# Will this change to a Trainium2 kernel pass its check?

The kernel runs 4 model parts in a row (lintf, samvit, mingru, tinystar) on the 8 cores of one Trainium2 chip. It is written with Tile and Bass and kept as a source tree under src/, which a build step joins into one file. The check builds it, runs it in the instruction-level simulator with the race detector on, and compares the outputs with a reference. The source before the change passes.

## The change

~~~diff
--- a/src/lintf/mlp.py
+++ b/src/lintf/mlp.py
@@ -27,6 +27,7 @@
     p.act.engine.preload_act_table(FN.Gelu_apprx_tanh)
     spin(p, 4, 6)
     h2 = norm(p, x1)
+    p.stream.through("s.own", after=h2[0])
     hid = up_gelu(p, t("l.hid"), t("l.h2T"), t("l.up"), t("l.cols"), C.BIAS_UP, (0, 1, 2, 3), h2, [p.stream.mark("l.up0", "l.up1", "l.up2", "l.up3")] * 4)
     steps = [(t("l.hid")[:, j, :], t("l.down")[:, j, :], hid[j], p.stream.mark(f"l.down{j // 8}")) for j in range(16)]
     m = chain(p, bank.ap, [bias_row(p, t("l.rows"), C.ROW_DOWN, ALL, 128)] + steps, bank.free, part="next")
--- a/src/mingru/mlp.py
+++ b/src/mingru/mlp.py
@@ -22,6 +22,7 @@
     xn = p.dve.after(m).scalar_tensor_tensor(t("m.xn2"), residual(p), root[:rows, :], t("m.gm"), ALU.mult, ALU.mult)
     (m,) = turn(p, t("m.xn2"), (0,), (FOUR,), xn)
     h2 = p.dve.after(m).tensor_copy(t("m.h2T"), bf16(p.bank[0])[:, 0 : 4 * rows].rearrange("p (k r) -> p k r", k=4))
+    p.stream.through("t.wv", after=h2)
     hid = []
     for c, (gb, ub) in enumerate(RING):
         for b, w in ((gb, t("m.gate")), (ub, t("m.up"))):
--- a/src/samvit/attend.py
+++ b/src/samvit/attend.py
@@ -47,6 +47,7 @@
     v = chain(p, vb.ap[:, 0:384], rows_by(t("s.hT"), t("s.wv"), slice(0, 384)) + [bias_row(p, t("s.rows"), C.ROW_V, slice(0, 384), 128)])
     v = p.dve.after(v).tensor_copy(t("s.v"), vb.ap[:, 0:384].rearrange("p (h f) -> p h f", h=6))
     vb.free = v
+    p.stream.through("t.kn", after=q)
     return [q, k], v
 def stage(p, side):
     return project(p, norm(p, side))
--- a/src/samvit/mlp.py
+++ b/src/samvit/mlp.py
@@ -44,6 +44,7 @@
     x1 = projected(p, heads)
     spin(p, 4, 6)
     h2, xh = norm(p, x1)
+    p.stream.through("m.wo", after=h2[0])
     hid = up_gelu(p, t("s.hid"), t("s.h2T"), t("s.up"), t("s.cols"), C.BIAS_UP, (0, 1, 6, 7), h2, [p.stream.mark("s.up0", "s.up1", "s.up2")] * 3)
     for c, out in enumerate(halves(p, PARTIAL)):
         steps = [bias_row(p, t("s.half"), C.ROW_DOWN, C.COLS[c], 128)]
--- a/src/schedule.py
+++ b/src/schedule.py
@@ -45,18 +45,18 @@
             nc.gpsimd.remote_dma_hostgen_rebase()
             k, mine = l_attend.stage(p)
             states = exchange.gather(p, "states", t("l.states"), t("l.mine").rearrange("p j f -> p (j f)"), mine)
-            p.stream.through("s.own", after=states.here)
+            p.stream.through("l.down1", after=states.here)
             y = l_mlp.stage(p, l_mix.stage(p, k, states))
             warm.spin(p, 0, 10)
             rows = exchange.swap(p, "rows", t("l.pair")[:, 0, :], t("l.pair")[:, 1, :], y)
-            p.stream.through("t.kn", after=rows.here)
+            p.stream.through("s.up2", after=rows.here)
         with p.section("samvit"):
             s_attend.prepare(p)
             qk, v = s_attend.stage(p, side)
             m_windows.prepare(p)
             mT = s_scores.stage(p, qk, v)
             heads = exchange.swap(p, "heads", t("s.other"), t("s.mT").rearrange("p j r -> p (j r)"), mT)
-            p.stream.through("m.wo", after=heads.here)
+            p.stream.through("s.down1", after=heads.here)
             s_mlp.early(p, mT)
             part = s_mlp.stage(p, heads)
             halves = exchange.scatter(p, "halves", t("s.halves"), t("s.part"), part, "R (m S j) c -> S (R m j) c", m=4, j=4)
@@ -67,29 +67,31 @@
             piece, y1 = m_windows.stage(p, None)
             pieces = exchange.gather(p, "pieces", t("m.pieces"), t("m.piece").rearrange("p k r -> p (k r)"), piece)
             p.stream.through("m.up", after=pieces.here)
-            exchange.to_first(p, "outs", [(p.gathered["y0"], t("l.pair")[:, 1, :]), (p.gathered["y1"], t("m.y1"))], y1)
             warm.spin(p, 1, 9)
             g = m_scan.stage(p, pieces)
             trail = exchange.scatter(p, "trail", t("m.gT"), t("m.g"), g)
-            p.stream.through("t.down", after=trail.here)
+            p.stream.through("m.down", after=trail.here)
             m_mlp.early(p)
             warm.spin(p, 1, 6)
             m_mlp.stage(p, trail)
+            exchange.to_first(p, "outs", [(p.gathered["y0"], t("l.pair")[:, 1, :]), (p.gathered["y1"], t("m.y1"))], y1)
         with p.section("tinystar"):
             t_query.prepare(p)
+            p.stream.through("t.vn")
             q, kv = t_query.stage(p)
+            exchange.gather(p, "y2", p.gathered["y2"], t("m.y2"), None)
             mT = t_attend.stage(p, q, *kv)
             h2 = t_mlp.project(p, mT)
             h2s = exchange.gather(p, "h2s", t("t.h2s"), t("t.h2T").rearrange("p k r -> p (k r)"), h2)
+            warm.spin(p, 6, 8)
             p.stream.hold(h2s.here)
         with tc.If(core == 0):
             outputs.by_rank(p, p.outs[0], p.gathered["y0"])
             outputs.by_fours(p, p.outs[1], p.gathered["y1"], 0, 16, 0)
+            outputs.by_fours(p, p.outs[2], p.gathered["y2"], 7, 3, 0)
+            outputs.by_fours(p, p.outs[2], p.gathered["y2"], 0, 7, 3)
         with p.section("tinystar_mlp"):
             shares = exchange.scatter(p, "shares", t("t.shares"), t("t.part"), t_mlp.stage(p, h2s), "R p (S c) -> S p R c")
-            exchange.gather(p, "y2", p.gathered["y2"], t("m.y2"), None)
             exchange.gather(p, "all", t("t.all"), t("t.y"), t_total.stage(p, shares))
-        outputs.by_fours(p, p.outs[2], p.gathered["y2"], 7, 3, 0)
-        outputs.by_fours(p, p.outs[2], p.gathered["y2"], 0, 7, 3)
         nc.scalar.dma_start(out=p.outs[3], in_=t("t.all").rearrange("p s c -> p (s c)"))
 
--- a/src/tinystar/attend.py
+++ b/src/tinystar/attend.py
@@ -38,7 +38,7 @@
         n = 128 if j < 5 else 65
         for s in range(C.PER_GROUP):
             b, rows = C.PER_GROUP * g + s, slice(C.PAD * s, C.PAD * s + C.PAD)
-            lane = p.pe.after(m, v if j == 5 else None, p.bank[MIX].free)
+            lane = p.pe.after(m, p.stream.mark("t.vn"), v if j == 5 else None, p.bank[MIX].free)
             last = j == 5 and s == 3
             r = (lane if last else lane.quiet).matmul(out[rows, :], t("t.prT")[:n, g, j, rows], t("t.vn")[:n, b, j, :], start=j == 0, stop=j == 5)
     return r
--- a/src/tinystar/query.py
+++ b/src/tinystar/query.py
@@ -33,6 +33,7 @@
     m, src = turned(p, t("t.xn")[:, 0:512], REPEATED, 0, xn)
     hT = affine(p, t("t.hT"), src, C.TILES_A, C.GAIN_A, C.BIAS_A, [m, p.cols_t])
     p.bank[0].free = hT
+    p.stream.through("t.down", after=hT)
     q, qb = None, p.bank[1]
     for j in range(6):
         q = chain(p, qb.ap[:, j * B : j * B + B], cols_by(t("t.hT"), t("t.wq"), slice(j * 128, j * 128 + 128)), hT)
--- a/src/tinystar/total.py
+++ b/src/tinystar/total.py
@@ -1,6 +1,8 @@
-from src.common.isa import ALU, X
+from src.common.mm import chain
+from src.tinystar import config as C
 def stage(p, shares):
-    t = p.t
-    m = p.dve.after(shares.there).tensor_reduce(t("t.sum"), t("t.shares").rearrange("p r c -> p c r"), X, ALU.add)
-    return p.dve.after(m).tensor_copy(t("t.y"), t("t.sum"))
+    t, n, bank = p.t, C.TOTAL, p.bank[0]
+    out = bank.ap[:n, 0:n]
+    m = chain(p, out, [(t("ident")[:n, :n], t("t.shares")[:, r, :]) for r in range(8)], [shares.there, bank.free])
+    return p.dve.after(m).tensor_copy(t("t.y"), out)
 
~~~

## Review

The diff retargets and adds p.stream.through calls and adds one wait through p.stream.mark, at src/tinystar/attend.py line 41. The diff edits the schedule, src/schedule.py: in what order do the streams, exchanges and sections stand before the change, and where is the stream object made or imported?

~~~text
$ cat -n src/schedule.py | sed -n '1,80p'
1	from contextlib import ExitStack
2	from src.common import consts, exchange, outputs, slots, warm
3	from src.common.program import Program
4	from src.lintf import attend as l_attend
5	from src.lintf import loads as l_loads
6	from src.lintf import mix as l_mix
7	from src.lintf import mlp as l_mlp
8	from src.lintf import plan as l_plan
9	from src.mingru import loads as m_loads
10	from src.mingru import mlp as m_mlp
11	from src.mingru import plan as m_plan
12	from src.mingru import scan as m_scan
13	from src.mingru import windows as m_windows
14	from src.samvit import attend as s_attend
15	from src.samvit import loads as s_loads
16	from src.samvit import mlp as s_mlp
17	from src.samvit import plan as s_plan
18	from src.samvit import scores as s_scores
19	from src.tinystar import attend as t_attend
20	from src.tinystar import keys as t_keys
21	from src.tinystar import loads as t_loads
22	from src.tinystar import mlp as t_mlp
23	from src.tinystar import plan as t_plan
24	from src.tinystar import query as t_query
25	from src.tinystar import total as t_total
26	PLAN = [*consts.PLAN, *slots.PLAN, *l_plan.PLAN, *s_plan.PLAN, *m_plan.PLAN, *t_plan.PLAN]
27	def fill(p, core):
28	    first, second = s_loads.batches(p, core)
29	    m_own, m_late = m_loads.batches(p)
30	    vec, kn, vn, t_first, t_late = t_loads.batches(p, core)
31	    for batches in (first, [kn], second, m_own, m_late, [vec], t_first, [vn], t_late):
32	        p.stream.add(batches)
33	def run(tc, ins, outs):
34	    with ExitStack() as stack, tc.manual_schedule():
35	        p = Program(tc, ins, outs, PLAN, stack)
36	        t, nc = p.t, p.nc
37	        p.stream.add(l_loads.batches(p))
38	        side = nc.vector.snap(nc.vector.partition_id() // 4)
39	        p.gathered = slots.gathered(p)
40	        with p.section("lintf"):
41	            p.stream.through("l.up0")
42	            core = nc.sync.partition_id()
43	            fill(p, core)
44	            consts.make(p)
45	            nc.gpsimd.remote_dma_hostgen_rebase()
46	            k, mine = l_attend.stage(p)
47	            states = exchange.gather(p, "states", t("l.states"), t("l.mine").rearrange("p j f -> p (j f)"), mine)
48	            p.stream.through("s.own", after=states.here)
49	            y = l_mlp.stage(p, l_mix.stage(p, k, states))
50	            warm.spin(p, 0, 10)
51	            rows = exchange.swap(p, "rows", t("l.pair")[:, 0, :], t("l.pair")[:, 1, :], y)
52	            p.stream.through("t.kn", after=rows.here)
53	        with p.section("samvit"):
54	            s_attend.prepare(p)
55	            qk, v = s_attend.stage(p, side)
56	            m_windows.prepare(p)
57	            mT = s_scores.stage(p, qk, v)
58	            heads = exchange.swap(p, "heads", t("s.other"), t("s.mT").rearrange("p j r -> p (j r)"), mT)
59	            p.stream.through("m.wo", after=heads.here)
60	            s_mlp.early(p, mT)
61	            part = s_mlp.stage(p, heads)
62	            halves = exchange.scatter(p, "halves", t("s.halves"), t("s.part"), part, "R (m S j) c -> S (R m j) c", m=4, j=4)
63	            p.stream.through("m.gate", after=halves.here)
64	        with p.section("mingru"):
65	            m_scan.prepare(p)
66	            t_keys.turn(p, range(0, 12), (4, 5, 6, 7), t_keys.double(p))
67	            piece, y1 = m_windows.stage(p, None)
68	            pieces = exchange.gather(p, "pieces", t("m.pieces"), t("m.piece").rearrange("p k r -> p (k r)"), piece)
69	            p.stream.through("m.up", after=pieces.here)
70	            exchange.to_first(p, "outs", [(p.gathered["y0"], t("l.pair")[:, 1, :]), (p.gathered["y1"], t("m.y1"))], y1)
71	            warm.spin(p, 1, 9)
72	            g = m_scan.stage(p, pieces)
73	            trail = exchange.scatter(p, "trail", t("m.gT"), t("m.g"), g)
74	            p.stream.through("t.down", after=trail.here)
75	            m_mlp.early(p)
76	            warm.spin(p, 1, 6)
77	            m_mlp.stage(p, trail)
78	        with p.section("tinystar"):
79	            t_query.prepare(p)
80	            q, kv = t_query.stage(p)
~~~

The order is shown: line 37 adds the lintf batches, fill at lines 27-32 adds the others in the order first, kn, second, m_own, m_late, vec, t_first, vn, t_late, and Program from src/common/program.py holds p.stream; where the class is defined was not shown. The calls use the names through, mark and hold, so src/common/stream.py is the natural file to open: what do they do to queues, waits and counts?

~~~text
$ cat -n src/common/stream.py | sed -n '1,70p'
1	from src.common.lanes import Mark
2	RING = 24
3	class Batch:
4	    def __init__(self, name, loads, queue="sync"):
5	        self.name, self.loads, self.queue = name, loads, queue
6	class Stream:
7	    def __init__(self, program):
8	        self.nc = program.nc
9	        self.ring = [program.tc.alloc_semaphore(f"load{i}") for i in range(RING)]
10	        self.order, self.issued = [], 0
11	        self.begin()
12	    def begin(self):
13	        self.count, self.live, self.done = [0] * RING, {}, []
14	    def add(self, batches):
15	        self.order += batches
16	    def through(self, name, after=None):
17	        self.hold(after)
18	        while True:
19	            batch = self.order.pop(0)
20	            self.issue(batch)
21	            if batch.name == name:
22	                return
23	    def hold(self, mark):
24	        if mark is not None:
25	            self.nc.sync.wait_ge(mark.sem, mark.count)
26	    def issue(self, batch):
27	        slot = self.issued % RING
28	        self.issued += 1
29	        engine = getattr(self.nc, batch.queue)
30	        if self.count[slot]:
31	            engine.wait_ge(self.ring[slot], self.count[slot])
32	        for dst, src in batch.loads:
33	            engine.dma_start(out=dst, in_=src).then_inc(self.ring[slot], 16)
34	        self.count[slot] += 16 * len(batch.loads)
35	        mark = self.live[batch.name] = Mark(self.ring[slot], self.count[slot])
36	        self.done += [(mark, dst) for dst, _ in batch.loads]
37	        return mark
38	    def move(self, dst, src, ready):
39	        self.nc.scalar.wait_ge(ready.sem, ready.count)
40	        mark = self.issue(Batch("move", [(dst, src)], "scalar"))
41	        self.done.append((mark, src))
42	        return mark
43	    def mark(self, *names):
44	        return [self.live.get(n) for n in names]
45	    def finish(self, done):
46	        for mark, ap in self.done:
47	            t = ap.tensor
48	            done.setdefault((mark.sem, mark.count), []).append(t[tuple(slice(None) for _ in t.shape)])
~~~

src/common/stream.py lines 16-44 show that through issues batches in list order, each on the queue that its batch names (line 29), that hold blocks nc.sync, that lines 30-31 wait on the old count of a reused ring slot, and that mark gives None for a name that is not live. Line 13 resets count and live. Program, imported at src/schedule.py line 3, decides when begin and finish run; what does a section boundary wait for and clear?

~~~text
$ cat -n src/common/program.py | sed -n '1,80p'
1	from contextlib import contextmanager
2	from src.common.arena import Arena
3	from src.common.lanes import EPOCH, Lane
4	from src.common.stream import Stream
5	class Bank:
6	    def __init__(self, ap):
7	        self.ap, self.free = ap, None
8	class Program:
9	    def __init__(self, tc, ins, outs, plan, stack):
10	        self.tc, self.nc = tc, tc.nc
11	        nc = tc.nc
12	        self.ins = {k: v[tuple(slice(None) for _ in v.shape)] for k, v in ins.items()}
13	        self.outs = [v[:, :] for v in outs]
14	        engines = dict(pe=nc.tensor, act=nc.scalar, dve=nc.vector, pool=nc.gpsimd)
15	        self.lanes = {k: Lane(k, e, tc.alloc_semaphore("lane_" + k)) for k, e in engines.items()}
16	        self.pe, self.act, self.dve, self.pool = (self.lanes[k] for k in engines)
17	        self.arena = Arena(tc, plan, stack)
18	        self.pairs = self.arena.pairs
19	        self.bank = [Bank(self.pairs[i // 2][:, i % 2, :]) for i in range(8)]
20	        self.stream = Stream(self)
21	        self.entered = False
22	    def t(self, name):
23	        return self.arena.ap(name)
24	    @contextmanager
25	    def section(self, name):
26	        done = {}
27	        EPOCH[0] += 1
28	        with self.tc.tile_critical(name=name, done=done):
29	            for lane in self.lanes.values():
30	                lane.begin()
31	            for bank in self.bank:
32	                bank.free = None
33	            self.stream.begin()
34	            self.finished, self.foreign = {}, []
35	            yield
36	            self.stream.finish(done)
37	            for sem, count, ap in self.foreign:
38	                done.setdefault((sem, count), []).append(whole(ap))
39	            for lane in self.lanes.values():
40	                assert lane.covered, f"{name}: the last instructions of {lane.name} raise nothing"
41	                if lane.count:
42	                    late = [whole(a) for n, a in lane.touched.items() if n not in self.finished]
43	                    done.setdefault((lane.sem, lane.count), []).extend(late)
44	            for tensor, mark in self.finished.values():
45	                done.setdefault((mark.sem, mark.count), []).append(tensor)
46	    def finish(self, ap, mark):
47	        self.finished[ap.tensor.name] = (whole(ap), mark)
48	def whole(ap):
49	    t = ap.tensor
50	    return t[tuple(slice(None) for _ in t.shape)]
~~~

src/common/program.py lines 28-36 show that begin runs inside each tile_critical and that finish hands its loads over through done. A load moved into tinystar therefore relies on a mark for readers in that section. The diff moves t.vn and the batches to t.down there, so which batches, tiles and marks carry these names in src/tinystar, and which readers lack a mark?

~~~text
$ grep -rnE 'Batch\(|stream\.|t\("t\.(vn|wo|up|down|wv|kn|vec|half|rows|cols|shares|wq|wk)"\)|cols_t' src/tinystar
src/tinystar/query.py:11:    p.cols_t = columns(p, t("t.cols"), parts, 7, None, p.act)
src/tinystar/query.py:18:    four = p.t("t.cols")[:, tiles : tiles + 24].rearrange("p (k v) -> p k v", v=4)
src/tinystar/query.py:29:    t, cols = p.t, p.t("t.cols")
src/tinystar/query.py:34:    hT = affine(p, t("t.hT"), src, C.TILES_A, C.GAIN_A, C.BIAS_A, [m, p.cols_t])
src/tinystar/query.py:38:        q = chain(p, qb.ap[:, j * B : j * B + B], cols_by(t("t.hT"), t("t.wq"), slice(j * 128, j * 128 + 128)), hT)
src/tinystar/query.py:53:    t, rows = p.t, p.t("t.rows")
src/tinystar/query.py:55:    wk = t("t.wk").rearrange("p k a e -> p k (a e)")
src/tinystar/query.py:57:    v = chain(p, vb.ap[:B, 0:64], rows_by(t("t.hT"), t("t.wv"), slice(0, 64)) + [bias_row(p, rows, C.ROW_V, slice(0, 64), B)])
src/tinystar/query.py:61:    return k, p.stream.move(t("t.vn")[64:65, :, 5, :], t("t.vnew"), v)
src/tinystar/total.py:4:    m = p.dve.after(shares.there).tensor_reduce(t("t.sum"), t("t.shares").rearrange("p r c -> p c r"), X, ALU.add)
src/tinystar/mlp.py:12:        x1 = chain(p, out, rows_by(t("t.mT"), t("t.wo"), C.COLS[c]), [mT, p.stream.mark("t.wo")], part="next")
src/tinystar/mlp.py:17:    p.dve.tensor_scalar(t("t.eighth"), t("t.rows")[0:2, :], 0.125, None, ALU.mult)
src/tinystar/mlp.py:25:    hid = up_gelu(p, t("t.hid"), x, t("t.up"), t("t.cols"), C.BIAS_UP, (0, 1, 2), h2s.there, [p.stream.mark("t.up")] * 3, per_bank=1)
src/tinystar/mlp.py:28:        steps = [(t("t.sel"), t("t.x1")[:, C.COLS[c]]), bias_row(p, t("t.eighth"), C.ROW_DOWN, C.COLS[c], C.TOTAL)] + [(t("t.hid")[:, j, :], t("t.down")[:, j, C.COLS[c]], hid[j], p.stream.mark("t.down")) for j in range(3)]
src/tinystar/loads.py:25:    plain = lambda name, src: Batch("t." + name, [(t("t." + name), i(src).rearrange("(k p) n -> p k n", p=128))])
src/tinystar/loads.py:29:        Batch("t.vec", wide_loads([i(n) for n in C.WIDE], t("t.wide")) + tall_loads([i(n) for n in C.TALL], t("t.tall")) + [
src/tinystar/loads.py:30:            (t("t.rows")[0:1, :], row("b_o")),
src/tinystar/loads.py:31:            (t("t.rows")[1:2, :], row("b_down")),
src/tinystar/loads.py:32:            (t("t.rows")[2:3, 0:64], row("b_k")),
src/tinystar/loads.py:33:            (t("t.rows")[2:3, 64:128], row("b_k")),
src/tinystar/loads.py:34:            (t("t.rows")[3:4, 0:64], row("b_v")),
src/tinystar/loads.py:37:        Batch("t.kn", cache(p, core, "k", t("t.kn"))),
src/tinystar/loads.py:38:        Batch("t.vn", cache(p, core, "v", t("t.vn"))),
src/tinystar/loads.py:40:    wk = [pair for a in range(2) for pair in split(t("t.wk")[:, :, a, :], "w_k")]
src/tinystar/loads.py:41:    first = [Batch("t.wq", split(t("t.wq"), "w_q")), Batch("t.wk", wk), Batch("t.wv", split(t("t.wv"), "w_v"))]
src/tinystar/loads.py:42:    return *own, first, [plain("wo", "w_o"), Batch("t.up", [(t("t.up"), tiled(i("w_up")))]), plain("down", "w_down")]
src/tinystar/attend.py:43:            r = (lane if last else lane.quiet).matmul(out[rows, :], t("t.prT")[:n, g, j, rows], t("t.vn")[:n, b, j, :], start=j == 0, stop=j == 5)
src/tinystar/residual.py:10:        steps = [(t("ident")[:B, :B], t("m.y2")[:B, C.CHUNKS[c]]), bias_row(p, t("t.rows"), C.ROW_O, C.COLS[c], B)]
src/tinystar/keys.py:9:            src = t("t.kn")[:, b, 2 * i : 2 * i + 2, :].rearrange("p j e -> p (j e)")
src/tinystar/keys.py:15:    return p.dve.tensor_copy(t("t.kn")[64:128, :, 5, :], t("t.kn")[0:64, :, 5, :])
~~~

src/tinystar/mlp.py line 12 has a mark for t.wo, and lines 25 and 28 carry marks for t.up and t.down. src/tinystar/loads.py line 42 puts those three last, after t.vn. But src/tinystar/query.py line 61 also writes t.vn[64:65, :, 5, :] through stream.move. What does that move wait for, and which engine and ring slot carry it relative to the t.vn load?

~~~text
$ cat -n src/tinystar/query.py | sed -n '8,62p'
8	def prepare(p):
9	    t, pool = p.t, p.pool
10	    parts = [(t("t.wide"), JOINED), (t("t.wide"), SIX), (t("t.tall"), [slice(0, 128)])]
11	    p.cols_t = columns(p, t("t.cols"), parts, 7, None, p.act)
12	    pool.tensor_copy(t("t.swap")[:, 0:64], t("ident")[:, 64:128])
13	    pool.tensor_copy(t("t.swap")[:, 64:128], t("ident")[:, 0:64])
14	    pool.tensor_copy(t("t.sel"), t("t.pick"))
15	    p.act.engine.preload_act_table(FN.Exp)
16	    p.zeros = [pool.memset(t("t.qq"), 0.0), pool.memset(t("t.pr")[:, :, 1, 320:384], 0.0)]
17	def affine(p, out, src, tiles, gain, bias, mark):
18	    four = p.t("t.cols")[:, tiles : tiles + 24].rearrange("p (k v) -> p k v", v=4)
19	    column = lambda v: four[:, :, v : v + 1].to_broadcast([128, 6, B])
20	    m = p.dve.after(mark).tensor_tensor(p.t("t.hf"), src, column(gain), ALU.mult)
21	    return p.dve.after(m).tensor_tensor(out, p.t("t.hf"), column(bias), ALU.add)
22	def turned(p, xn, tiles, bank, mark):
23	    dst = bf16(p.bank[bank])[:, 0 : 6 * B]
24	    for n, s in enumerate(tiles):
25	        lane = p.pe.after(mark, p.bank[bank].free)
26	        m = (lane if n == 5 else lane.quiet).transpose(dst[:, n * B : n * B + B], xn[:, s], p.t("ident")[:B, :B])
27	    return m, dst.rearrange("p (k r) -> p k r", k=6)
28	def stage(p):
29	    t, cols = p.t, p.t("t.cols")
30	    x = t("m.y2")[:B, :]
31	    root = statistics(p, x, C.CHUNKS, t("stat"), t("mean"), t("root")[:, 0:1], C.EPS, None)
32	    xn = centred(p, t("t.xn")[:, 0:512], x, t("mean"), t("root")[:, 0:1], root)
33	    m, src = turned(p, t("t.xn")[:, 0:512], REPEATED, 0, xn)
34	    hT = affine(p, t("t.hT"), src, C.TILES_A, C.GAIN_A, C.BIAS_A, [m, p.cols_t])
35	    p.bank[0].free = hT
36	    q, qb = None, p.bank[1]
37	    for j in range(6):
38	        q = chain(p, qb.ap[:, j * B : j * B + B], cols_by(t("t.hT"), t("t.wq"), slice(j * 128, j * 128 + 128)), hT)
39	    out = qb.ap[:, 0 : 6 * B].rearrange("p (k r) -> p k r", k=6)
40	    bias = cols[:, C.BIAS_Q : C.BIAS_Q + 6].rearrange("p (k a) -> p k a", a=1).to_broadcast([128, 6, B])
41	    q = p.dve.after(q).tensor_tensor(t("t.hf"), out, bias, ALU.add)
42	    q = p.dve.after(q).tensor_scalar(t("t.qT"), t("t.hf"), C.SCALE, None, ALU.mult)
43	    s = chain(p, p.bank[0].ap[:, 0 : 6 * B], [(t("t.swap"), t("t.qT").rearrange("p k r -> p (k r)"))], [q, p.bank[0].free])
44	    swapped = p.bank[0].ap[:, 0 : 6 * B].rearrange("p (k r) -> p k r", k=6)
45	    marks = []
46	    for lo, even, odd in ((0, t("t.qT"), swapped), (64, swapped, t("t.qT"))):
47	        for first, src in ((0, even), (6, odd)):
48	            dst, part = t("t.qq")[lo : lo + 64, :, first : first + 6], src[lo : lo + 64, :, :].rearrange("p k r -> p r k")
49	            marks.append(p.act.after(s, p.zeros).copy(dst, part) if src is swapped else p.dve.after(s, p.zeros).tensor_copy(dst, part))
50	    p.bank[0].free = marks
51	    return marks, new_entries(p, hT)
52	def new_entries(p, hT):
53	    t, rows = p.t, p.t("t.rows")
54	    kb, vb = p.bank[2], p.bank[3]
55	    wk = t("t.wk").rearrange("p k a e -> p k (a e)")
56	    k = chain(p, kb.ap[:, 0:B], cols_by(t("t.hT"), wk, slice(0, 128)) + [bias_col(p, rows, C.ROW_K, slice(0, 128), B)], hT)
57	    v = chain(p, vb.ap[:B, 0:64], rows_by(t("t.hT"), t("t.wv"), slice(0, 64)) + [bias_row(p, rows, C.ROW_V, slice(0, 64), B)])
58	    k = p.act.after(k).copy(t("t.kT")[64:128, :, 2, 64], kb.ap[64:128, 0:B])
59	    v = p.act.after(v).copy(t("t.vnew"), vb.ap[:B, 0:64])
60	    kb.free = vb.free = v
61	    return k, p.stream.move(t("t.vn")[64:65, :, 5, :], t("t.vnew"), v)
~~~

src/tinystar/mlp.py line 12 showed the mark for t.wo, and src/tinystar/loads.py line 38 showed that the t.vn load is built by cache. Which partitions and which j of t.vn does that load write: does it touch row 64 of block 5, which src/tinystar/query.py line 61 also writes?

~~~text
$ cat -n src/tinystar/loads.py | sed -n '1,42p'
1	import numpy as np
2	from concourse import bass
3	from src.common.stream import Batch
4	from src.common.vectors import tall_loads, tiled, wide_loads
5	from src.tinystar import config as C
6	def cache(p, core, name, tile):
7	    src = p.ins[f"tinystar_{name}_past"].rearrange("(m s j) o n e -> m s j (o n) e", m=3, s=8)
8	    loads = []
9	    for m in range(3):
10	        mine = src[m, bass.ds(core, 1), :, :, :].rearrange("s j n e -> (s j) n e")
11	        rows = slice(4 * m, 4 * m + 4)
12	        for part, first, deep in ((tile[0:64, rows, :, :], 0, 6), (tile[64:128, rows, 0:5, :], 384, 5)):
13	            keys = mine[:, first : first + 64 * deep, :].rearrange("j (p t) e -> p j t e", t=deep)
14	            loads.append((part, keys))
15	    return loads
16	def selection():
17	    out = np.zeros((8, 12, 96), np.float32)
18	    for r in range(8):
19	        for i in range(12):
20	            out[r, i, 32 * (i // 4) + 4 * r + i % 4] = 1
21	    return out
22	def batches(p, core):
23	    i, t = (lambda n: p.ins["tinystar_" + n]), p.t
24	    split = lambda tile, src: list(zip((tile[:, 0:4], tile[:, 4:6]), tiled(i(src), joined=True)))
25	    plain = lambda name, src: Batch("t." + name, [(t("t." + name), i(src).rearrange("(k p) n -> p k n", p=128))])
26	    row = lambda n: i(n).rearrange("(a n) -> a n", a=1)
27	    table = p.nc.inline_tensor(selection(), name="row_selection")
28	    own = [
29	        Batch("t.vec", wide_loads([i(n) for n in C.WIDE], t("t.wide")) + tall_loads([i(n) for n in C.TALL], t("t.tall")) + [
30	            (t("t.rows")[0:1, :], row("b_o")),
31	            (t("t.rows")[1:2, :], row("b_down")),
32	            (t("t.rows")[2:3, 0:64], row("b_k")),
33	            (t("t.rows")[2:3, 64:128], row("b_k")),
34	            (t("t.rows")[3:4, 0:64], row("b_v")),
35	            (t("t.pick"), table[bass.ds(core, 1), :, :].rearrange("a i n -> (a i) n")),
36	        ]),
37	        Batch("t.kn", cache(p, core, "k", t("t.kn"))),
38	        Batch("t.vn", cache(p, core, "v", t("t.vn"))),
39	    ]
40	    wk = [pair for a in range(2) for pair in split(t("t.wk")[:, :, a, :], "w_k")]
41	    first = [Batch("t.wq", split(t("t.wq"), "w_q")), Batch("t.wk", wk), Batch("t.wv", split(t("t.wv"), "w_v"))]
42	    return *own, first, [plain("wo", "w_o"), Batch("t.up", [(t("t.up"), tiled(i("w_up")))]), plain("down", "w_down")]
~~~

src/tinystar/loads.py line 12 shows that the t.vn load writes partitions 0-63 in six blocks and 64-127 in blocks 0-4 alone, so the move at src/tinystar/query.py line 61, to row 64 of block 5, shares no byte with it. Its wait is for t.vnew. The t.vn mark in the diff leads to src/common/lanes.py: how do its lanes flatten, drop or keep several waits?

~~~text
$ grep -rnE '[a-z]' src/common/lanes.py
2:class Mark:
3:    def __init__(self, sem, count):
4:        self.sem, self.count, self.epoch = sem, count, EPOCH[0]
5:class Quiet:
6:    def __init__(self, lane):
7:        self.lane = lane
8:    def __getattr__(self, op):
9:        return lambda *args, **how: self.lane.issue(op, False, args, how)
10:class Lane:
11:    def __init__(self, name, engine, sem):
12:        self.name, self.engine, self.sem = name, engine, sem
13:        self.quiet = Quiet(self)
14:        self.begin()
15:    def begin(self):
16:        self.count, self.covered, self.seen, self.touched = 0, True, {}, {}
17:    def after(self, *marks):
18:        for m in marks:
19:            if isinstance(m, (list, tuple)):
20:                self.after(*m)
21:            elif m is not None and m.epoch == EPOCH[0] and self.seen.get(id(m.sem), 0) < m.count:
22:                self.engine.wait_ge(m.sem, m.count)
23:                self.seen[id(m.sem)] = m.count
24:        return self
25:    def issue(self, op, marked, args, how):
26:        for a in (*args, *how.values()):
27:            tensor = getattr(a, "tensor", None)
28:            if tensor is not None and tensor.name not in self.touched:
29:                self.touched[tensor.name] = a
30:        inst = getattr(self.engine, op)(*args, **how)
31:        self.covered = marked
32:        if not marked:
33:            return None
34:        inst.then_inc(self.sem, 1)
35:        self.count += 1
36:        return Mark(self.sem, self.count)
37:    def __getattr__(self, op):
38:        return lambda *args, **how: self.issue(op, True, args, how)
~~~

src/common/lanes.py lines 17-23 answer that after flattens lists, skips None and older epochs, and issues a wait for each mark not yet seen, so the PE waits for t.vn and for the move separately. The diff also moves exchange.gather of y2 before t_attend and its outputs into tc.If. In src/common/exchange.py, which semaphores, buffers and completion marks does gather use?

~~~text
$ grep -rnE '[a-z]' src/common/exchange.py
1:from concourse.libnrt import CoreAddress, get_dma_mask_from_physical, logical_to_physical_core_id
2:from concourse.replica_groups import get_cc_xor_peer_info
3:from src.common.isa import GROUP
4:from src.common.lanes import Mark
7:class Sent:
8:    def __init__(self, here, there):
9:        self.here, self.there = here, there
10:def _semaphores(p, name):
11:    return [p.tc.alloc_semaphore(f"{name}_{end}", fresh=True) for end in ("in", "out")]
12:def _track(p, arrived, n, dst, sent, m, src):
13:    p.foreign += [(arrived, n, dst), (sent, m, src)]
14:    return Sent(Mark(sent, m), Mark(arrived, n))
15:def flat(marks):
16:    if isinstance(marks, (list, tuple)):
17:        return [m for part in marks for m in flat(part)]
18:    return [] if marks is None else [marks]
19:def _broadcast(p, name, dst, src, ready, **how):
20:    arrived, sent = _semaphores(p, name)
21:    pool, last = p.nc.gpsimd, flat(ready)
22:    p.pool.after(last[:-1])
23:    if not p.entered:
24:        how["bir_kernel_barrier"], p.entered = GROUP, True
25:    trigger = pool.remote_dma_broadcast_einops(dst, src, remote_sem=arrived, local_sem=sent, **how)
26:    if last:
27:        trigger.wait_op(last[-1].sem, last[-1].count, "sem-ge")
28:    return _track(p, arrived, trigger.ins.remote_sem_inc(), dst, sent, pool.remote_dma_broadcast_local_sem_inc, src)
29:def gather(p, name, every, mine, ready):
30:    return _broadcast(p, name, every, mine, ready, repeat="R p f -> S p R f")
31:def scatter(p, name, out, mine, ready, pattern="R p S f -> S p R f", **sizes):
32:    return _broadcast(p, name, out, mine, ready, rearrange=pattern, sizes=sizes or None)
33:def swap(p, name, theirs, mine, ready):
34:    arrived, sent = _semaphores(p, name)
35:    pool = p.nc.gpsimd
36:    for arm in pool.switch_core_id(n=CORES_PER_NODE):
37:        peer = get_cc_xor_peer_info(arm.logical, 4)
38:        pool.wait_ge(ready.sem, ready.count)
39:        pool.remote_dma(theirs, mine, remote_sem=arrived, local_sem=sent, pid=peer.peer_pid, routing_id=peer.peer_routing_id, dma_engine_mask=peer.peer_dma_mask)
40:    n = bin(peer.peer_dma_mask).count("1")
41:    return _track(p, arrived, n, theirs, sent, n, mine)
42:def to_first(p, name, pieces, ready):
(57 lines in all)
~~~

src/common/exchange.py lines 19-28 show a broadcast into dst with fresh semaphores; but for the bir_kernel_barrier argument of the first one (lines 23-24), they name no wait for the receivers. With ready None, y2 may land while a slower core still works, past m_mlp's trail. The old place stood behind h2s. The name p.gathered comes from slots.gathered at src/schedule.py line 39: where does src/common/slots.py place it?

~~~text
$ grep -rnE 'slots|gathered|[mt]\.(y2|h2s|shares|all|vn|vnew|kn)"|def |alloc|offset|pool|at=' src/common/slots.py
10:    ("t.h2s", (128, 8, 72), BF16),
11:    ("t.shares", (96, 8, 96), BF16),
12:    ("t.all", (96, 8, 96), BF16),
15:def gathered(p):
16:    return {n: p.nc.dram_tensor("gathered_" + n, list(s), BF16)[:, :, :] for n, s in OUTPUTS.items()}
~~~

src/common/slots.py line 16 answers that gathered y0, y1 and y2 are DRAM tensors apart from SBUF tiles, and line 11 shows t.shares as BF16; the arena was not shown. The diff also adds warm.spin(p, 6, 8) after the h2s gather and the t.vn mark at src/tinystar/attend.py line 41. Which banks and waits does that file use, and do all reads of t.vn stand behind both marks?

~~~text
$ cat -n src/tinystar/attend.py | sed -n '1,60p'
1	from src.common.isa import ALU, FN, X, XY
2	from src.common.turn import bf16
3	from src.common.warm import spin
4	from src.tinystar import config as C
5	from src.tinystar.residual import early
6	SIZES = (384, 321)
7	MIX = 2
8	def scores(p, g, q, k):
9	    t, pair = p.t, p.pairs[1 + g]
10	    for s in range(C.PER_GROUP):
11	        b, out = C.PER_GROUP * g + s, slice(C.PAD * s, C.PAD * s + C.PAD)
12	        for half in range(2):
13	            lo = 64 * half
14	            lane = p.pe.after(q, k, p.bank[2 + 2 * g].free, p.bank[3 + 2 * g].free)
15	            last = s == 3 and half == 1
16	            m = (lane if last else lane.quiet).matmul(pair[out, half, 0:384], t("t.qq")[lo : lo + 64, b, :], t("t.kT")[lo : lo + 64, b, :, :].rearrange("p i n -> p (i n)"), start=True, stop=True)
17	    return m
18	def highest(p, g, m):
19	    return p.dve.after(m).tensor_reduce(p.t("t.top")[:, g : g + 1], p.pairs[1 + g][:, :, 0:384], XY, ALU.max, negate=True)
20	def raised(p, g, top):
21	    t, pair = p.t, p.pairs[1 + g]
22	    for half, n in enumerate(SIZES):
23	        m = p.act.after(top, p.zeros).activation(t("t.pr")[:, g, half, 0:n], pair[:, half, 0:n], FN.Exp, bias=t("t.top")[:, g : g + 1], accum_out=t("t.tot")[:, g, half : half + 1])
24	    p.bank[2 + 2 * g].free = p.bank[3 + 2 * g].free = m
25	    return m
26	def weights(p, g, m):
27	    t, bank = p.t, p.bank[g % 2]
28	    dst = bf16(bank)[:, 0:768].rearrange("p (j r) -> p j r", j=6)
29	    for j in range(6):
30	        lane = p.pe.after(m, bank.free)
31	        a = (j // 2) * 128
32	        k = (lane if j == 5 else lane.quiet).transpose(dst[:, j, :], t("t.pr")[:, g, j % 2, a : a + 128], t("ident"))
33	    bank.free = p.dve.after(k).tensor_copy(t("t.prT")[:, g, :, :], dst)
34	    return bank.free
35	def values(p, g, m, v):
36	    t, out = p.t, p.bank[MIX].ap[:, 64 * g : 64 * g + 64]
37	    for j in range(6):
38	        n = 128 if j < 5 else 65
39	        for s in range(C.PER_GROUP):
40	            b, rows = C.PER_GROUP * g + s, slice(C.PAD * s, C.PAD * s + C.PAD)
41	            lane = p.pe.after(m, v if j == 5 else None, p.bank[MIX].free)
42	            last = j == 5 and s == 3
43	            r = (lane if last else lane.quiet).matmul(out[rows, :], t("t.prT")[:n, g, j, rows], t("t.vn")[:n, b, j, :], start=j == 0, stop=j == 5)
44	    return r
45	def collected(p, m, inv):
46	    t, bank = p.t, p.bank[0]
47	    src = p.bank[MIX].ap[:, 0:192].rearrange("p (g e) -> p g e", g=3)
48	    d = p.dve.after(m, inv).tensor_tensor(t("t.mix"), src, t("t.inv").rearrange("p (g a) -> p g a", a=1).to_broadcast([128, 3, 64]), ALU.mult)
49	    p.bank[MIX].free = d
50	    dst = bf16(bank)[0:64, 0:384]
51	    for g in range(C.GROUPS):
52	        lane = p.pe.after(d, bank.free)
53	        k = (lane if g == 2 else lane.quiet).transpose(dst[:, 128 * g : 128 * g + 128], t("t.mix")[:, g, :], t("ident"))
54	    by_seq = dst.rearrange("p (b r) -> p b r", r=C.PAD)
55	    for par in range(2):
56	        d = p.dve.after(k).tensor_copy(t("t.mT")[64 * par : 64 * par + 64, :, :].rearrange("p j b -> p b j"), by_seq[:, :, 6 * par : 6 * par + 6])
57	    bank.free = d
58	    return d
59	def stage(p, q, k, v):
60	    groups = range(C.GROUPS)
~~~

src/tinystar/attend.py answers that line 43 is that file's read of t.vn, behind the diff's mark at line 41, with v added for j 5; bank 6 belongs to pairs[3] and is freed at line 24, and the PE waits at line 30. The stream.through names in the diff need the right order: which batches do the loads list?

~~~text
$ grep -rnE 'Batch\(f?"[lsm]\.|Batch\(name|tile_pool|\.tile\(|def spin|\("t\.(vn|kn|wo|up|down|vnew|sum)", ?\(|return .*(own|late|first|second)' src
src/tinystar/plan.py:16:        ("t.kn", (128, 12, 6, 64), BF16),
src/tinystar/plan.py:17:        ("t.vn", (128, 12, 6, 64), BF16),
src/tinystar/plan.py:26:        ("t.wo", (128, 6, 768), BF16),
src/tinystar/plan.py:27:        ("t.up", (128, 6, 384), BF16),
src/tinystar/plan.py:28:        ("t.down", (128, 3, 768), BF16),
src/tinystar/plan.py:36:        ("t.vnew", (12, 64), BF16),
src/tinystar/plan.py:53:        ("t.sum", (96, 96), F32),
src/tinystar/loads.py:42:    return *own, first, [plain("wo", "w_o"), Batch("t.up", [(t("t.up"), tiled(i("w_up")))]), plain("down", "w_down")]
src/samvit/loads.py:7:    w = lambda name, src: Batch("s." + name, list(zip((t("s." + name)[:, 0:4, :], t("s." + name)[:, 4:6, :]), tiled(i(src), joined=True))))
src/samvit/loads.py:13:        Batch("s.vec", wide_loads([i(n) for n in C.WIDE], t("s.wide")) + tall_loads([i(n) for n in C.TALL], t("s.tall"))),
src/samvit/loads.py:14:        Batch("s.rows", wide_loads([i(n) for n in C.ROWS], t("s.rows"))),
src/samvit/loads.py:15:        Batch("s.hank", [(t("s.hank"), bass.AP(i("pos_bias").tensor, 384, [[1, 128], [1023, 6], [1, 128]]))]),
src/samvit/loads.py:19:        Batch("s.own", [(t("s.own"), pick(half))]),
src/samvit/loads.py:20:        Batch("s.far", [(t("s.far"), pick(1 - half))]),
src/samvit/loads.py:21:        *[Batch(f"s.up{c}", [(t("s.up")[:, 2 * c : 2 * c + 2, :], up[:, 2 * c : 2 * c + 2, :])]) for c in range(3)],
src/samvit/loads.py:23:    return first, [
src/samvit/loads.py:24:        *[Batch(f"s.down{c}", [(t("s.down")[:, 6 * c : 6 * c + 6, :], down[:, 6 * c : 6 * c + 6, :])]) for c in range(2)],
src/common/warm.py:1:def spin(p, bank, count, after=None):
src/mingru/loads.py:6:    plain = lambda name, src: Batch("m." + name, [(t("m." + name), i(src).rearrange("(k p) n -> p k n", p=128))])
src/mingru/loads.py:7:    w = lambda name, src: Batch("m." + name, [(t("m." + name), tiled(i(src)))])
src/mingru/loads.py:9:    small = Batch("m.vec", tall_loads([i("b_u"), i("b_f")], t("m.vec")) + [
src/mingru/loads.py:15:    return own, [w("gate", "w_mgate"), w("up", "w_mup"), plain("down", "w_mdown")]
src/lintf/mix.py:19:    return chain(p, p.bank[RESIDUAL].ap, [(t("ident"), t("l.x")), bias_row(p, t("l.rows"), C.ROW_O, ALL, 128)], p.bank[RESIDUAL].free, part="first")
src/lintf/loads.py:6:    w = lambda name, src: Batch("l." + name, [(t("l." + name), tiled(i(src)))])
src/lintf/loads.py:8:        Batch("l.x", [(t("l.x"), i("x"))]),
src/lintf/loads.py:9:        Batch("l.vec", wide_loads([i(n) for n in C.WIDE], t("l.wide")) + tall_loads([i("b_mup")], t("l.tall")), "scalar"),
src/lintf/loads.py:10:        Batch("l.rows", wide_loads([i(n) for n in C.ROWS], t("l.rows")), "scalar"),
src/lintf/loads.py:17:    out += [Batch(f"l.up{k}", [(t("l.up")[:, k, :], up[:, k, :])]) for k in range(4)]
src/lintf/loads.py:18:    out += [Batch(f"l.down{c}", [(t("l.down")[:, 8 * c : 8 * c + 8, :], down[:, 8 * c : 8 * c + 8, :])]) for c in range(2)]
~~~

src/samvit/loads.py lines 19-24 and src/mingru/loads.py line 15 fit the order of names in the diff; src/common/warm.py line 1 showed spin's signature, not its body, and no arena lines appeared. The t.vn load and the move are now unordered, with interleaved, disjoint bytes by src/tinystar/loads.py line 12. At what granularity does the race detector compare accesses, according to docs?

~~~text
$ grep -rnE '[Rr]ace (detector|detection|check)|race_detect|data race|overlap(s|ping)? .*(byte|partition|access|region)|(byte|partition).* overlap' docs
(library or docs, not printed)
~~~

The docs grep did not settle the granularity for SBUF; docs/trainium-docs/memories/02-psum.md line 206 says for PSUM that the simulator's race detector reports two engines' accesses to the same bank and quadrant when nothing orders them, even where their bytes differ. The t.vn load and the move touch disjoint bytes, and the read at src/tinystar/attend.py line 43 waits for the load, and from j 5 on for the move too. Arena placement, the spin body, the PSUM bank 0 users in t_mlp and the internals of tile_critical stay unread. Does the changed kernel pass the check?

## Verdict

1. The change delays many loads, issues t.vn, t.wo, t.up and t.down inside tinystar, moves the y2 gather and its outputs earlier, and sums t.shares on the PE.
2. Before, t.vn was issued in mingru, so the mingru section's hand-over through done (program.py 36) likely ordered it. Now the mark at attend.py 41 does: lanes.py 17-23 issues that wait, and at j 5 the move's wait as well, before the matmul at line 43.
3. The heaviest risk is query.py 61: the move writes t.vn[64:65, :, 5, :] without waiting for the load. loads.py 12 writes partitions 64-127 in blocks 0-4 only and block 5 in partitions 0-63, so no byte is shared. That the detector compares exact bytes in SBUF is likely, not read.
4. Ring: batches t.vn, t.wo, t.up, t.down and move take five consecutive slots of 24 (stream.py 27), so their counts do not mix.
5. t.wo has its mark at mlp.py 12; t.up and t.down are used after the tinystar section, where older marks are absent and the section edge likely orders them.
6. The y2 gather has no wait for receivers, but its target is its own DRAM tensor (slots.py 16), so it overwrites no SBUF tile.
7. Open: arena placement, spin's body, and bank 0 in t_mlp before the new sum. The moved loads go later, and shares.there likely follows the bank's readers. Result: passes.

Forecast: passes.

## The check

~~~text
tile_stack_lintf_samvit_mingru_tinystar.py: 45 modules, 1487 lines
Relative error of output 0 in the simulator: 2.730e-03
Relative error of output 1 in the simulator: 4.127e-03
Relative error of output 2 in the simulator: 5.113e-03
Relative error of output 3 in the simulator: 6.109e-03
1 passed
~~~

## What the pass rests on

The answer came out as a pass, with output 3 at 6.109e-03 relative error. The order with most at stake in the lines read is the wait for t.vn at src/tinystar/attend.py line 41, because the load now runs in the same section as its reader. With that mark alone removed, does the check report a race between the load and the matmul?

The mark of t.vn at src/tinystar/attend.py line 41 makes the PE wait until the six DMAs of the batch have raised their ring semaphore before line 43 reads the tile. The load is now issued in the tinystar section itself, so the section's edge no longer orders it ahead of the matmul. The move's wait v comes at j 5, and the move goes out on the scalar queue, not on the load's sync queue, without a wait for the load, so it does not imply the load. Without the mark the kernel should fail with a data race between the DMA writes and the matmul reads of t.vn.

~~~diff
--- a/src/tinystar/attend.py
+++ b/src/tinystar/attend.py
@@ -38,7 +38,7 @@
         n = 128 if j < 5 else 65
         for s in range(C.PER_GROUP):
             b, rows = C.PER_GROUP * g + s, slice(C.PAD * s, C.PAD * s + C.PAD)
-            lane = p.pe.after(m, p.stream.mark("t.vn"), v if j == 5 else None, p.bank[MIX].free)
+            lane = p.pe.after(m, v if j == 5 else None, p.bank[MIX].free)
             last = j == 5 and s == 3
             r = (lane if last else lane.quiet).matmul(out[rows, :], t("t.prT")[:n, g, j, rows], t("t.vn")[:n, b, j, :], start=j == 0, stop=j == 5)
     return r
~~~

The build should succeed and the run should stop with a RaceCondition from the race detector, likely between a DMA of the t.vn batch on the sync queue and a PE matmul that reads t.vn in the tinystar section.

~~~text
tile_stack_lintf_samvit_mingru_tinystar.py: 45 modules, 1487 lines
E   concourse.bass_interp.WorkerRaceCondition: Worker process crashed during simulation: 1 (exit code 1), 2 (exit code 1), 3 (exit code 1), 4 (exit code 1), 5 (exit code 1), 6 (exit code 1), 7 (exit code 1), 8 (exit code 1)
E   Worker 1 raised bass_rust.RaceCondition: Single-core race (core 0)
E   READ(timed_kernel/t.vn_155) without proper synchronization with prior op WRITE(timed_kernel/t.vn_155) that updates load15 to 32, but this READ only waited on load15 >= 16. The prior op is SDMA packets on HWDGE queue of SP (qSPDynamicHW) engines 0,1,2,3,4,5,6,7,8,9,10,11,12,13,14,15 (#73 on engine 0).
E   Prior Instruction I-2895 :  SP DMACopy wait:S[load15]>=16 out=[dt.bfloat16@timed_kernel/t.vn_155_set:[[4608, 64], [384, 4], [1, 384]], R64[SP_bcreg0_lo:SP_bcreg0_hi]] in=[dt.bfloat16@tinystar_v_past_set:R[SP_tmp_3760][[384, 64], [45056, 4], [1, 384]], R64[SP_bcreg0_lo:SP_bcreg0_hi]] queue=qSPDynamicHW mode=Copy oob_is_err=True cce_op=AluOpType.bypass single_packet=False ant_dge_precooked=False  update:S[load15]+=16 layer=timed_kernel
E   Current Instruction I-3075 :  PE Matmult wait:S[lane_dve]>=96 out=[dt.float32@pair1_set:[[1024, 32], [1, 64]]] in=[dt.bfloat16@timed_kernel/t.vn_155_set:[[4608, 128], [1, 64]], dt.bfloat16@timed_kernel/t.prT_3063_set:[[2304, 128], [1, 32]]] start_tensor_calc=True stop_tensor_calc=False tile_size=(128, 32) tile_position=(0, 0)  layer=timed_kernel
E   Prior WRITE AP: PhysicalAccessPattern(ap=[[4608, 64], [384, 4], [1, 384]], offset=0, dtype=dt.bfloat16, dynamic_ap_info=None, memref='timed_kernel/t.vn_155', memsetref='timed_kernel/t.vn_155_set', shape_register=None, bass_ap=None)
E   Current READ AP: PhysicalAccessPattern(ap=[[4608, 128], [1, 64]], offset=0, dtype=dt.bfloat16, dynamic_ap_info=None, memref='timed_kernel/t.vn_155', memsetref='timed_kernel/t.vn_155_set', shape_register=None, bass_ap=None)
E   Shadow view of prior WRITE:1186
E   Shadow view of current READ:1301
E   Prior Instruction Traceback:
E     File "test_sim_stack_lintf_samvit_mingru_tinystar.py", line 1161, in test_tile_stack_lintf_samvit_mingru_tinystar
E       _rtest()
E     File "test_sim_stack_lintf_samvit_mingru_tinystar.py", line 867, in test_tile_stack_lintf_samvit_mingru_tinystar
E       _ret = tile_stack_lintf_samvit_mingru_tinystar_kernel(tc, ins, outs)
E     File "src/main.py:16, in tile_stack_lintf_samvit_mingru_tinystar_kernel
E       schedule__run(tc, ins, outs)
E     File "src/schedule.py:80, in schedule__run
E       p.stream.through("t.vn")
E     File "src/common/stream.py:20, in through
E       self.issue(batch)
E     File "src/common/stream.py:33, in issue
E       engine.dma_start(out=dst, in_=src).then_inc(self.ring[slot], 16)
E   Current Instruction Traceback:
E     File "test_sim_stack_lintf_samvit_mingru_tinystar.py", line 1161, in test_tile_stack_lintf_samvit_mingru_tinystar
E       _rtest()
E     File "test_sim_stack_lintf_samvit_mingru_tinystar.py", line 867, in test_tile_stack_lintf_samvit_mingru_tinystar
E       _ret = tile_stack_lintf_samvit_mingru_tinystar_kernel(tc, ins, outs)
E     File "src/main.py:16, in tile_stack_lintf_samvit_mingru_tinystar_kernel
E       schedule__run(tc, ins, outs)
E     File "src/schedule.py:83, in schedule__run
E       mT = tinystar_attend__stage(p, q, *kv)
E     File "src/tinystar/attend.py:71, in tinystar_attend__stage
E       m = tinystar_attend__values(p, g, by_keys[g], v)
E     File "src/tinystar/attend.py:43, in tinystar_attend__values
E       r = (lane if last else lane.quiet).matmul(out[rows, :], t("t.prT")[:n, g, j, rows], t("t.vn")[:n, b, j, :], start=j == 0, stop=j == 5)
E     File "src/common/lanes.py:9, in <lambda>
E       return lambda *args, **how: self.lane.issue(op, False, args, how)
E     File "src/common/lanes.py:30, in issue
E       inst = getattr(self.engine, op)(*args, **how)
E   caused by RuntimeError: in instruction I-3075: OpDebugInfo(OpDebugInfoData { op_name: None, tensorizer_id: None, filename: Some("tile_stack_lintf_samvit_mingru_tinystar.py"), lineno: Some(94), bass_funcname: Some("common_lanes__Lane.issue"), kernel_name: Some("test_tile_stack_lintf_samvit_mingru_tinystar:timed_kernel"), 
E   (The other workers' errors are in this exception's `raised`, and on stderr.)
1 failed
~~~

## Why

The changed schedule issues the t.vn batch inside the tinystar section on the sync queue, and the mark at src/tinystar/attend.py line 41 makes the PE wait for that batch's ring semaphore before the matmul at line 43 reads t.vn. With the mark the check passed; with that mark alone removed, the run ended in a RaceCondition, printed for core 0: a t.vn DMA raises load15 to 32, but the matmul's read had waited only for load15 >= 16. The runs do not isolate the other delayed loads, the earlier y2 gather, the new sum or the move into t.vn. In this kernel, t.vn loaded in mingru and read in tinystar held without a mark before the change, while t.vn loaded and read in tinystar held with the mark and raced without it.

Read before the verdict: src/schedule.py:1-80, src/common/stream.py:1-70, src/common/program.py:1-80, src/tinystar/query.py:8-62, src/tinystar/loads.py:1-42, src/tinystar/attend.py:1-60.
